# Will this change to a Trainium2 kernel pass its check?

The kernel runs 3 model parts in a row (gemma1b, dsv2, olmo1) on the 8 cores of one Trainium2 chip. It is written with Tile and Bass and kept as a source tree under src/, which a build step joins into one file. The check builds it, runs it in the instruction-level simulator with the race detector on, and compares the outputs with a reference. The source before the change passes.

## The change

~~~diff
--- a/src/gemma1b/keys.py
+++ b/src/gemma1b/keys.py
@@ -4,7 +4,7 @@
 from src.gemma1b.config import OWN, TILES
 def run(env, m, t):
     nc, lanes, c, b = env.nc, env.lanes, env.c, env.banks
-    uses = [m.xgo, m.sq, m.wk, m.kprod, m.kraw, m.ksq, m.krs, m.rs, m.ko, c.ones, c.gain, c.eps, c.cs1, b[0], b[1], b[3], b[7]]
+    uses = [m.xgo, m.sq, m.wk, m.wv, m.kprod, m.kraw, m.ksq, m.krs, m.rs, m.kvo, c.ones, c.gain, c.eps, c.cs1, *b[:4], b[7]]
     with lanes.section("gemma.keys", uses + entry.query_uses(env, m, t)) as s:
         pe, act, dve = s.pe, s.act, s.dve
         s.warm()
@@ -20,14 +20,22 @@
             last = nc.tensor.matmul(b[0][:, :OWN], c.ones[:, :], m.ksq[:, i, :], start=i == 0, stop=i == 1)
         total = pe.up(last)
         turned = entry.turn_queries(env, s, m)
+        for part in range(2):
+            for k in range(TILES):
+                last = nc.tensor.matmul(b[2][:, OWN * part : OWN * part + OWN], m.wv[:, k, 128 * part : 128 * part + 128], m.xgo[:, k, :], start=k == 0, stop=k == TILES - 1)
+        values = pe.up(last)
         shared = heads.share(nc, s, m.krs[:], b[7][:, :OWN], of_x)
-        norms.root(nc, s, m.rs[:], b[7][:, :OWN], c.eps[:, 4:5], (dve, shared), scale=1.0 / 1152)
+        first = norms.root(nc, s, m.rs[:], b[7][:, :OWN], c.eps[:, 4:5], (dve, shared), scale=1.0 / 1152)
         prod = m.kprod[:].rearrange("p (a b) t -> p a b t", a=2)
         terms = heads.products(nc, s, m.kraw, c.cs1, prod, raws)
         heads.sums(nc, s, m.kraw, prod, terms)
         root = heads.factor(nc, s, m.krs[:], b[0][:, :OWN], c.eps[:, 1:2], shared, total)
         entry.leave_queries(env, s, m, t, 0, turned)
         nc.vector.wait_ge(act.sem, root)
-        s.free(dve, dve.up(nc.vector.tensor_tensor(m.ko[:], m.kraw[:], norms.over_tiles(m.krs[:], 2), ALU.mult)), m.ko)
+        dve.up(nc.vector.tensor_tensor(m.kvo[:, 0:2, :], m.kraw[:], norms.over_tiles(m.krs[:], 2), ALU.mult))
+        nc.vector.wait_ge(act.sem, first)
+        nc.vector.wait_ge(pe.sem, values)
+        got = b[2][:, : 2 * OWN].rearrange("p (n t) -> p n t", n=2)
+        s.free(dve, dve.up(nc.vector.tensor_tensor(m.kvo[:, 2:4, :], got, norms.over_tiles(m.rs[:], 2), ALU.mult)), m.kvo)
         entry.leave_queries(env, s, m, t, 1, turned)
 
--- a/src/gemma1b/plan.py
+++ b/src/gemma1b/plan.py
@@ -17,10 +17,8 @@
     "kprod": (A + 6624, [128, 4, 48], F32),
     "ksq": (A + 7392, [128, 2, 48], BF16),
     "krs": (A + 7584, [128, 48], F32),
-    "ko": (A + 7776, [128, 2, 48], BF16),
-    "vo": (A + 7968, [128, 2, 48], BF16),
-    "kall": (A + 8160, [128, 8, 2, 48], BF16),
-    "vall": (A + 9696, [128, 8, 2, 48], BF16),
+    "kvo": (A + 7776, [128, 4, 48], BF16),
+    "kvall": (A + 8160, [128, 8, 4, 48], BF16),
     "xgo": (A + 11232, [128, 9, 48], BF16),
     "xq": (W + 69312, [128, 2, 1152], BF16),
     "sqq": (W + 73920, [128, 9, 192], BF16),
--- a/src/gemma1b/queries.py
+++ b/src/gemma1b/queries.py
@@ -1,29 +1,20 @@
-from src.common import norms
-from src.common.consts import ALU, gain
+from src.common.consts import gain
 from src.gemma1b import heads
-from src.gemma1b.config import OWN, QUERIES as Q, ROWS, TILES
+from src.gemma1b.config import QUERIES as Q, ROWS, TILES
 def run(env, m):
     nc, lanes, c, b = env.nc, env.lanes, env.c, env.banks
-    uses = [m.xgq, m.xgo, m.sqq, m.wq, m.wv, m.qprod, m.qraw, m.qsq, m.qt, m.vo, m.rs, m.rq, c.ones, c.gain, c.eps, c.csq, b[6], b[1], b[0], b[3]]
+    uses = [m.xgq, m.sqq, m.wq, m.qprod, m.qraw, m.qsq, m.qt, m.rq, c.ones, c.gain, c.eps, c.csq, b[6], b[1], b[3]]
     with lanes.section("gemma.queries", uses) as s:
         pe, act, dve = s.pe, s.act, s.dve
-        s.warm()
         ready = []
         for bank, part in ((b[6], 0), (b[1], 1)):
             for k in range(TILES):
                 last = nc.tensor.matmul(bank[:, :Q], m.wq[:, k, 128 * part : 128 * part + 128], m.xgq[:, k, :], start=k == 0, stop=k == TILES - 1)
             ready.append(pe.up(last))
         counts, raws = heads.leave(nc, s, m.qsq, m.qraw, b[6][:, :Q], b[1][:, :Q], gain(c, "gemma1b_g_qn"), ready)
-        for part in range(2):
-            for k in range(TILES):
-                last = nc.tensor.matmul(b[0][:, OWN * part : OWN * part + OWN], m.wv[:, k, 128 * part : 128 * part + 128], m.xgo[:, k, :], start=k == 0, stop=k == TILES - 1)
-        values = pe.up(last)
         prod = m.qprod[:].rearrange("p (a b) t -> p a b t", a=2)
         terms = heads.products(nc, s, m.qraw, c.csq, prod, raws)
         s.free(dve, heads.sums(nc, s, m.qt, prod, terms), m.qt)
-        nc.vector.wait_ge(pe.sem, values)
-        got = b[0][:, : 2 * OWN].rearrange("p (n t) -> p n t", n=2)
-        s.free(dve, dve.up(nc.vector.tensor_tensor(m.vo[:], got, norms.over_tiles(m.rs[:], 2), ALU.mult)), m.vo)
         for g in range(2):
             rows = slice(ROWS * g, ROWS * g + ROWS)
             for k in range(TILES):
--- a/src/gemma1b/scores.py
+++ b/src/gemma1b/scores.py
@@ -3,17 +3,17 @@
 from src.gemma1b.config import ROWS
 def run(env, m):
     nc, lanes, c, b = env.nc, env.lanes, env.c, env.banks
-    uses = [m.qt, m.rq, m.kall, m.vall, m.vt, m.v, m.sm, m.p, m.pt, m.st, c.mask1, c.ident, *b[:5]]
+    uses = [m.qt, m.rq, m.kvall, m.vt, m.v, m.sm, m.p, m.pt, m.st, c.mask1, c.ident, *b[:5]]
     with lanes.section("gemma.scores", uses) as s:
         pe, act, dve = s.pe, s.act, s.dve
         ready = []
         for g in range(2):
             for part in range(2):
-                last = nc.tensor.matmul(b[g][:ROWS, :384], m.qt[:, part, ROWS * g : ROWS * g + ROWS], m.kall[:, :, part, :], start=part == 0, stop=part == 1)
+                last = nc.tensor.matmul(b[g][:ROWS, :384], m.qt[:, part, ROWS * g : ROWS * g + ROWS], m.kvall[:, :, part, :], start=part == 0, stop=part == 1)
             ready.append(pe.up(last))
         groups = [(b[g][:ROWS, :384], c.mask1[:ROWS, g, :], m.sm[:ROWS, g, :], m.p[:ROWS, g, :], m.st[:ROWS, 2 * g : 2 * g + 2], ready[g]) for g in range(2)]
         counts = softmax.exps(nc, s, groups, lambda g: m.rq[:ROWS, g : g + 1])
-        packed = dve.up(nc.vector.tensor_copy(m.vt[:].rearrange("p n (c t) -> p c n t", c=8), m.vall[:]))
+        packed = dve.up(nc.vector.tensor_copy(m.vt[:].rearrange("p n (c t) -> p c n t", c=8), m.kvall[:, :, 2:4, :]))
         for g in range(2):
             nc.tensor.wait_ge(act.sem, counts[g])
             for i in range(3):
--- a/src/schedule.py
+++ b/src/schedule.py
@@ -55,35 +55,34 @@
     for loads in (setup.first_gains(env.ins, t), [wk]):
         stream.batch(*loads, queue=nc.scalar)
     rows = g_entry.own_rows(env.ins, g, pid), g_entry.query_rows(env.ins, g, pid)
-    stream.run(([rows[0]], setup.own_angles(env.ins, t, pid), [rows[1]], [wq], [wv], setup.query_angles(env.ins, env.c, t, pid)))
+    stream.run(([rows[0]], setup.own_angles(env.ins, t, pid), [rows[1]], [wv], [wq], setup.query_angles(env.ins, env.c, t, pid)))
     setup.identity(nc, env.lanes, env.c, t)
-    with Round(tc, [g.kall[:], g.vall[:], g.ysums0[:], g.ysums1[:], g.hall0[:], g.hall1[:], g.hallc[:]]) as r:
+    with Round(tc, [g.kvall[:], g.ysums0[:], g.ysums1[:], g.hall0[:], g.hall1[:], g.hallc[:]]) as r:
         g_entry.own(env, g, t)
         setup.fill_gains(nc, env.lanes, env.arena, env.c, t)
         setup.fill_own(nc, env.lanes, env.arena, env.c, t)
         g_keys.run(env, g, t)
-        r.gather(0, g.ko[:])
+        r.gather(0, g.kvo[:])
+        stream.sent(env.lanes)
+        stream.gate()
+        lifts = g_layer.lift_loads(env, g)
+        stream.run(([wo], [lifts[0]]))
         setup.fill_queries(nc, env.lanes, env.arena, env.c, t)
         setup.mask(nc, env.lanes, env.c, t)
         g_queries.run(env, g)
-        r.gather(1, g.vo[:])
-        stream.sent(env.lanes)
-        stream.gate()
-        lifts = g_layer.lift_loads(env, g)
-        stream.run(([wo], [lifts[0]]))
         g_scores.run(env, g)
         g_entry.residual(env, g)
         setup.load_rest(nc, env.ins, env.c, t)
         g_mix.run(env, g)
-        r.scatter(2, g.yhead0[:])
-        r.scatter(3, g.yhead1[:])
+        r.scatter(1, g.yhead0[:])
+        r.scatter(2, g.yhead1[:])
         stream.sent(env.lanes)
         stream.gate()
         stream.run(([lifts[1]], [lifts[2]], [d_layer.attention_loads(env, d)["w_lift"]]))
         g_attn_out.run(env, g)
-        r.gather(4, g.h20[:])
-        r.gather(5, g.h21[:])
-        r.gather(6, g.h2c[:])
+        r.gather(3, g.h20[:])
+        r.gather(4, g.h21[:])
+        r.gather(5, g.h2c[:])
         stream.sent(env.lanes, [g.pause, g.pause, g.pause])
         setup.fill_rest(nc, env.lanes, env.arena, env.c, t)
 def gemma_ffn(env, g, d):
~~~

## Review

The diff moves stream.sent, stream.gate and the wo load in src/schedule.py ahead of gemma queries, and merges two gathers into one of kvo. Where are sent, gate, gather, scatter, Round, fill_queries, mask, turn_queries and leave_queries defined?

~~~text
$ grep -rnE 'def (sent|gate|run|batch|gather|scatter|fill_queries|fill_own|mask|identity|turn_queries|leave_queries|query_uses|query_angles|lift_loads|section|warm|free|up|root|share)\b|class ' src
src/olmo1/mix.py:4:def run(env, m):
src/olmo1/cache.py:4:def run(env, m, chunk):
src/olmo1/token.py:3:def run(env, m):
src/gemma1b/mix.py:4:def run(env, m):
src/gemma1b/queries.py:5:def run(env, m):
src/gemma1b/layer.py:7:def lift_loads(env, m):
src/gemma1b/fold.py:4:def run(env, m, second, out):
src/gemma1b/scores.py:4:def run(env, m):
src/gemma1b/attn_out.py:4:def run(env, m):
src/gemma1b/heads.py:22:def share(nc, s, out, of_x, ready):
src/gemma1b/entry.py:31:def query_uses(env, m, t):
src/gemma1b/entry.py:33:def turn_queries(env, s, m):
src/gemma1b/entry.py:35:def leave_queries(env, s, m, t, g, turned):
src/gemma1b/keys.py:5:def run(env, m, t):
src/schedule.py:36:def run(tc, ins, outs, stack):
src/common/arena.py:5:class Arena:
src/common/stream.py:1:class Stream:
src/common/stream.py:7:    def sent(self, lanes, pause=()):
src/common/stream.py:15:    def gate(self):
src/common/stream.py:17:    def batch(self, *loads, queue=None):
src/common/stream.py:29:    def run(self, batches):
src/common/order.py:2:class Line:
src/common/order.py:5:    def up(self, ins):
src/common/order.py:9:class Section:
src/common/order.py:19:    def free(self, line, count, *tensors):
src/common/order.py:26:    def warm(self):
src/common/order.py:35:class Lanes:
src/common/order.py:40:    def section(self, name, uses):
src/common/setup.py:28:def identity(nc, lanes, c, t):
src/common/setup.py:43:def query_angles(ins, c, t, pid):
src/common/setup.py:71:def fill_own(nc, lanes, arena, c, t):
src/common/setup.py:78:def fill_queries(nc, lanes, arena, c, t):
src/common/setup.py:87:def mask(nc, lanes, c, t):
src/common/env.py:5:class Env:
src/common/exchange.py:4:class Round:
src/common/exchange.py:16:    def gather(self, i, mine, pattern="R p n t -> S p R n t"):
src/common/exchange.py:18:    def scatter(self, i, mine, pattern="R p S n t -> S p R n t"):
src/common/norms.py:8:def root(nc, s, out, bank, bias, ready, scale=1.0):
src/dsv2/latent.py:5:def run(env, m):
src/dsv2/layer.py:35:def lift_loads(env, m):
(45 lines in all)
~~~

The grep placed Round at src/common/exchange.py line 4, sent, gate and batch in src/common/stream.py, and Section in src/common/order.py. How does Round pair each gather index with a landing tile, a semaphore and a shape, given that indices 1 to 6 became 1 to 5?

~~~text
$ cat -n src/common/exchange.py | sed -n '1,60p'
1	from concourse import mybir
2	from concourse.libnrt import get_dma_mask_from_physical, logical_to_physical_core_id, PhysicalAddress
3	CHIP = [list(range(8))]
4	class Round:
5	    def __init__(self, tc, into):
6	        self.tc, self.into = tc, into
7	    def __enter__(self):
8	        self.ctx = self.tc.collective(replica_groups=CHIP, shared_outs=self.into, sems=len(self.into))
9	        self.cc = self.ctx.__enter__()
10	        return self
11	    def __exit__(self, *exc):
12	        return self.ctx.__exit__(*exc)
13	    def _send(self, i, mine, **how):
14	        count = self.cc.remote_dma_broadcast_einops(self.into[i], mine, remote_sem=self.cc.sems[i], **how)
15	        self.cc.wait_inc(self.cc.sems[i], count, acquire=[self.into[i]])
16	    def gather(self, i, mine, pattern="R p n t -> S p R n t"):
17	        self._send(i, mine, repeat=pattern)
18	    def scatter(self, i, mine, pattern="R p S n t -> S p R n t"):
19	        self._send(i, mine, rearrange=pattern)
20	    def last_send(self):
21	        return self.cc.last_trigger
22	    def to_rank0(self, i, mine, place):
23	        tc, cc, every = self.tc, self.cc, self.into[i]
24	        for arm in tc.SwitchCoreId(engines=[mybir.EngineType.Pool], n=128):
25	            rank = arm.logical % 8
26	            if rank:
27	                pid, rid, mask = _route(arm, 0)
28	                cc.remote_dma(place(rank), mine, remote_sem=cc.sems[i], pid=pid, routing_id=rid, dma_engine_mask=mask)
29	            else:
30	                phys = [logical_to_physical_core_id(arm.logical + r, arm.node_id_4) for r in range(8)]
31	                total = sum(get_dma_mask_from_physical(p, phys[0]).bit_count() for p in phys[1:])
32	                cc.wait_inc(cc.sems[i], total, acquire=[every])
33	def _route(arm, rank):
34	    phys = logical_to_physical_core_id(arm.logical - arm.logical % 8 + rank, arm.node_id_4)
35	    to = PhysicalAddress.from_phys(phys, node_id=arm.node_id_4)
36	    return to.pnc, to.rid, get_dma_mask_from_physical(int(arm) % 128, phys)
37	def on_rank0(tc, body):
38	    for arm in tc.SwitchCoreId(engines=[mybir.EngineType.SP], n=128):
39	        if arm.logical % 8 == 0:
40	            body()
~~~

Round pairs index i with into[i] and sems[i], so kvall, ysums0, ysums1, hall0, hall1, hallc match 0 to 5 in the new order. The moved stream.sent and stream.gate now follow the keys section: what do they wait on, and which engine and count?

~~~text
$ cat -n src/common/stream.py | sed -n '1,45p'
1	class Stream:
2	    DEPTH = 8
3	    def __init__(self, tc):
4	        self.tc, self.turn = tc, 0
5	        self.sems = [tc.alloc_semaphore(f"stream{i}") for i in range(self.DEPTH)]
6	        self.left, self.ticks, self.need = tc.alloc_semaphore("left"), 0, 0
7	    def sent(self, lanes, pause=()):
8	        with lanes.section("sent", list(pause[:1])) as s:
9	            s.pool.up(self.tc.nc.gpsimd.nop())
10	            for t in pause:
11	                self.tc.nc.gpsimd.wait_ge(s.pool.sem, s.pool.n)
12	                s.pool.up(self.tc.nc.gpsimd.memset(t[:], 0.0))
13	            self.tc.nc.gpsimd.nop().then_inc(self.left, 1)
14	        self.ticks += 1
15	    def gate(self):
16	        self.need = self.ticks
17	    def batch(self, *loads, queue=None):
18	        queue = queue or self.tc.nc.sync
19	        sem = self.sems[self.turn % self.DEPTH]
20	        loads = list(loads)
21	        tensors = list({id(load[0]): load[0] for load in loads}.values())
22	        with self.tc.tile_critical(name=f"load{self.turn}", done={(sem, 16 * len(loads)): [t[:] for t in tensors]}):
23	            if self.need:
24	                queue.wait_ge(self.left, self.need)
25	                self.need = 0
26	            for tensor, source, *dst in loads:
27	                queue.dma_start(dst[0] if dst else tensor[:], source).then_inc(sem, 16)
28	        self.turn += 1
29	    def run(self, batches):
30	        for loads in batches:
31	            self.batch(*loads)
32	def pieces(tensor, source, cuts, dst=None):
33	    dst = tensor[:] if dst is None else dst
34	    edges = [0, *cuts, source.shape[1]]
35	    return [(tensor, source[:, a:z, :], dst[:, a:z, :]) for a, z in zip(edges, edges[1:])]
~~~

The section uses lists in the diff changed for keys, queries and scores: how does Section in src/common/order.py order a tile, and what do free, warm and the section end wait on?

~~~text
$ cat -n src/common/order.py | sed -n '1,60p'
1	ENGINES = ("pe", "act", "dve", "pool")
2	class Line:
3	    def __init__(self, sem):
4	        self.sem, self.n = sem, 0
5	    def up(self, ins):
6	        ins.then_inc(self.sem, 1)
7	        self.n += 1
8	        return self.n
9	class Section:
10	    def __init__(self, tc, name, sems, uses):
11	        self.tc, self.name, self.uses, self.done = tc, name, list(uses), {}
12	        self.lines = {e: Line(sems[e]) for e in ENGINES}
13	        self.early = set()
14	    def __enter__(self):
15	        self.pe, self.act, self.dve, self.pool = (self.lines[e] for e in ENGINES)
16	        self.ctx = self.tc.tile_critical(name=self.name, done=self.done)
17	        self.ctx.__enter__()
18	        return self
19	    def free(self, line, count, *tensors):
20	        self.done.setdefault((line.sem, count), []).extend(t[:] for t in tensors)
21	        self.early |= {id(t) for t in tensors}
22	    def release(self, *tensors):
23	        for line in self.lines.values():
24	            if line.n:
25	                self.free(line, line.n, *tensors)
26	    def warm(self):
27	        self.pool.up(self.tc.nc.gpsimd.nop())
28	    def __exit__(self, *exc):
29	        if exc[0] is None:
30	            last = [t[:] for t in self.uses if id(t) not in self.early]
31	            for line in self.lines.values():
32	                if line.n:
33	                    self.done.setdefault((line.sem, line.n), []).extend(last)
34	        return self.ctx.__exit__(*exc)
35	class Lanes:
36	    RING = 4
37	    def __init__(self, tc):
38	        self.tc, self.turn = tc, 0
39	        self.sets = [{e: tc.alloc_semaphore(f"lane_{e}{i}") for e in ENGINES} for i in range(self.RING)]
40	    def section(self, name, uses):
41	        sems = self.sets[self.turn % self.RING]
42	        self.turn += 1
43	        return Section(self.tc, name, sems, uses)
~~~

Stream.batch rotates eight semaphores and lets the first batch after gate wait on left. Lanes rotates four semaphore sets with counts starting at zero, and warm is a Pool nop that adds to the pool line. What do fill_own, fill_queries and mask, named in src/schedule.py of the diff, use, and do they depend on the ring position?

~~~text
$ cat -n src/common/setup.py | sed -n '26,100p'
26	    t.where = nc.inline_tensor(tables.positions(), "positions32")
27	    return t
28	def identity(nc, lanes, c, t):
29	    with lanes.section("setup.ident", [c.ident, c.ident32, t.diag, t.key1]) as s:
30	        nc.vector.wait_ge(s.pool.sem, s.pool.up(nc.gpsimd.iota(t.diag[:], [[1, 128]], base=0, channel_multiplier=-1)))
31	        s.dve.up(nc.vector.tensor_scalar(c.ident[:], t.diag[:], 0.0, None, ALU.is_equal))
32	        s.dve.up(nc.vector.tensor_scalar(c.ident32[:], t.diag[:], 0.0, None, ALU.is_equal))
33	        s.pool.up(nc.gpsimd.iota(t.key1[:], [[1, 8], [8, 48]], base=0, channel_multiplier=0))
34	def first_gains(ins, t):
35	    yield t.norm, ins["gemma1b_g_a"].rearrange("(p k) -> p k", k=9)
36	    for name, (first, rows, _, _) in GAINS.items():
37	        if 0 < first < LATER:
38	            yield t.grow, ins[name].rearrange("(r d) -> r d", d=128), t.grow[first - 9 : first - 9 + rows, :]
39	def own_angles(ins, t, pid):
40	    for i, name in enumerate(("cos", "sin")):
41	        mine = ins["gemma1b_" + name].rearrange("(j c) d -> c j d", c=8)[bass.ds(pid, 1), :, :]
42	        yield t.own, mine.rearrange("o j d -> (o j) d"), t.own[:48, i, :]
43	def query_angles(ins, c, t, pid):
44	    for i, name in enumerate(("cos", "sin")):
45	        tiles = ins["gemma1b_" + name].rearrange("(s k p) d -> s p k d", s=2, p=96)
46	        yield t.query, tiles[bass.ds(pid % 2, 1), :, :, :].rearrange("o p k d -> (o p) k d"), t.query[:96, i, :, :]
47	    yield c.pos, t.where[:, bass.ds(pid * 4 + 2, 4)], c.pos[:, 2:6]
48	def load_rest(nc, ins, c, t):
49	    nc.sync.dma_start(t.turns[:], t.tables[:, :])
50	    nc.sync.dma_start(c.pos[:, 0:2], t.where[:, 0:2])
51	    for name, (first, rows, _, _) in GAINS.items():
52	        if first >= LATER:
53	            at = first - LATER
54	            nc.sync.dma_start(t.grow2[at : at + rows, :], ins[name].rearrange("(r d) -> r d", d=128))
55	    for row, name in ((92 - LATER, "olmo1_cos"), (93 - LATER, "olmo1_sin")):
56	        twice = ins[name][:, :].unsqueeze(1).to_broadcast([1, 2, 64])
57	        nc.sync.dma_start(t.grow2[row : row + 1, :].rearrange("p (r d) -> p r d", r=2), twice)
58	    for i, name in enumerate(("cos", "sin")):
59	        nc.sync.dma_start(t.cs2[:, i, :, :], ins["dsv2_" + name].rearrange("(q p) d -> p q d", p=128))
60	def gains(nc, dve, c, got, first, last):
61	    for at, count, added, factor in [*GAINS.values(), (92, 2, 0.0, 1.0)]:
62	        if first <= at < last:
63	            dve.up(nc.vector.tensor_scalar(c.gain[:, at : at + count], got[:, at - first : at - first + count], added, factor, ALU.add, ALU.mult))
64	def fill_gains(nc, lanes, arena, c, t):
65	    b = arena.banks
66	    with lanes.section("setup.gains", [c.ident, c.gain, t.grow, b[0]]) as s:
67	        count = LATER - 9
68	        rows = s.pe.up(nc.tensor.transpose(half(b[0])[:, 0:count], t.grow[:count, :], c.ident[:count, :count]))
69	        nc.vector.wait_ge(s.pe.sem, rows)
70	        gains(nc, s.dve, c, half(b[0]), 9, LATER)
71	def fill_own(nc, lanes, arena, c, t):
72	    bank = arena.banks[2]
73	    with lanes.section("setup.own", [c.ident, c.cs1, t.own, bank]) as s:
74	        for i in range(2):
75	            last = nc.tensor.transpose(half(bank)[:, 48 * i : 48 * i + 48], t.own[:48, i, :], c.ident[:48, :48])
76	        nc.vector.wait_ge(s.pe.sem, s.pe.up(last))
77	        s.dve.up(nc.vector.tensor_copy(c.cs1[:].rearrange("p a t -> p (a t)"), half(bank)[:, :96]))
78	def fill_queries(nc, lanes, arena, c, t):
79	    bank = arena.banks[2]
80	    with lanes.section("setup.queries", [c.ident, c.csq, t.query, bank]) as s:
81	        for i in range(2):
82	            for k in range(2):
83	                at = 192 * i + 96 * k
84	                last = nc.tensor.transpose(half(bank)[:, at : at + 96], t.query[:96, i, k, :], c.ident[:96, :96])
85	        nc.scalar.wait_ge(s.pe.sem, s.pe.up(last))
86	        s.act.up(nc.scalar.copy(c.csq[:].rearrange("p a t -> p (a t)"), half(bank)[:, :384]))
87	def mask(nc, lanes, c, t):
88	    with lanes.section("setup.mask", [c.mask1, c.pos, t.key1, t.late]) as s:
89	        dve = s.dve
90	        key = t.key1[:].rearrange("p c j -> p (c j)")
91	        edge = lambda i: c.pos[:, 2 + i : 3 + i]
92	        late = [dve.up(nc.vector.tensor_scalar(t.late[:, g, :], key, edge(2 * g), FAR, ALU.is_gt, ALU.mult)) for g in range(2)]
93	        early = [dve.up(nc.vector.tensor_scalar(c.mask1[:, g, :], key, edge(2 * g + 1), FAR, ALU.is_le, ALU.mult)) for g in range(2)]
94	        nc.vector.wait_ge(dve.sem, early[1])
95	        dve.up(nc.vector.tensor_tensor(c.mask1[:], c.mask1[:], t.late[:], ALU.add))
96	def fill_rest(nc, lanes, arena, c, t):
97	    b = arena.banks
98	    uses = [c.ident, c.ones32, c.weights2, c.turn32, c.turn64, c.gain, c.mask2, c.cos2, c.sin2, c.pos, t.turns, t.grow2, t.key2, t.cs2, t.cs2r, b[1], b[3]]
99	    with lanes.section("setup2", uses) as s:
100	        pe, act, dve, pool = s.pe, s.act, s.dve, s.pool
~~~

In setup.py fill_own and fill_queries both take bank 2 in sections that list it, and the keys section now lists banks 0 to 3 and 7 too. Within keys the value matmuls come straight after entry.turn_queries: which banks, tiles and engine counts do turn_queries and leave_queries use in src/gemma1b/entry.py?

~~~text
$ cat -n src/gemma1b/entry.py | sed -n '1,62p'
1	from concourse import bass
2	from src.common import norms
3	from src.common.arena import half
4	from src.common.consts import ALU, EPS
5	from src.gemma1b.config import OWN, ROWS, TILES
6	def own_rows(ins, m, pid):
7	    return m.xo, ins["gemma1b_x"].rearrange("(j c) d -> c j d", c=8)[bass.ds(pid, 1), :, :].rearrange("o j d -> (o j) d"), m.xo[:OWN, :]
8	def query_rows(ins, m, pid):
9	    mine = ins["gemma1b_x"].rearrange("(s g p) d -> s p g d", s=2, p=ROWS)[bass.ds(pid % 2, 1), :, :, :]
10	    return m.xq, mine.rearrange("o p g d -> (o p) g d"), m.xq[:ROWS, :, :]
11	def _turned(nc, s, bank, rows, tokens, ident):
12	    spread = rows.rearrange("t (p k) -> t k p", k=TILES)
13	    for k in range(TILES):
14	        last = nc.tensor.transpose(half(bank)[:, tokens * k : tokens * k + tokens], spread[:, k, :], ident)
15	    return s.pe.up(last), half(bank)[:, : tokens * TILES].rearrange("p (n t) -> p n t", n=TILES)
16	def own(env, m, t):
17	    nc, c, b = env.nc, env.c, env.banks
18	    with env.lanes.section("gemma.own", [m.xo, m.xgo, m.sq, t.norm, t.norm32, c.ident, c.ones, c.eps, b[6]]) as s:
19	        dve = s.dve
20	        nc.vector.memset(c.ones[:], 1.0)
21	        for i, value in enumerate(EPS):
22	            nc.vector.memset(c.eps[:, i : i + 1], value)
23	        full, x = _turned(nc, s, b[6], m.xo[:OWN, :], OWN, c.ident[:OWN, :OWN])
24	        got = dve.up(nc.vector.tensor_scalar(t.norm32[:], t.norm[:], 1.0, None, ALU.add))
25	        nc.vector.wait_ge(dve.sem, got)
26	        nc.vector.wait_ge(s.pe.sem, full)
27	        xg = dve.up(nc.vector.tensor_tensor(m.xgo[:], x, norms.over_tokens(t.norm32[:], OWN), ALU.mult))
28	        nc.scalar.wait_ge(dve.sem, xg)
29	        s.act.up(norms.squares(nc, m.sq[:], x))
30	        s.free(dve, xg, m.xgo, t.norm32)
31	def query_uses(env, m, t):
32	    return [m.xq, m.xgq, m.sqq, t.norm32, env.c.ident, env.banks[4], env.banks[5]]
33	def turn_queries(env, s, m):
34	    return [_turned(env.nc, s, env.banks[4 + g], m.xq[:ROWS, g, :], ROWS, env.c.ident[:ROWS, :ROWS]) for g in range(2)]
35	def leave_queries(env, s, m, t, g, turned):
36	    nc, (full, x) = env.nc, turned[g]
37	    at = slice(ROWS * g, ROWS * g + ROWS)
38	    nc.vector.wait_ge(s.pe.sem, full)
39	    xg = s.dve.up(nc.vector.tensor_tensor(m.xgq[:, :, at], x, norms.over_tokens(t.norm32[:], ROWS), ALU.mult))
40	    nc.scalar.wait_ge(s.dve.sem, xg)
41	    s.act.up(norms.squares(nc, m.sqq[:, :, at], x))
42	    if g:
43	        s.free(s.dve, xg, m.xgq)
44	def residual(env, m):
45	    nc, c, b = env.nc, env.c, env.banks
46	    with env.lanes.section("gemma.residual", [m.xo, m.xt, c.ident, b[7]]) as s:
47	        for k in range(TILES):
48	            last = nc.tensor.transpose(half(b[7])[:, 48 * k : 48 * k + 48], m.xo[:OWN, 128 * k : 128 * k + 128], c.ident[:OWN, :OWN])
49	        own = s.pe.up(last)
50	        nc.vector.wait_ge(s.pe.sem, own)
51	        s.dve.up(nc.vector.tensor_copy(m.xt[:].rearrange("p n t -> p (n t)"), half(b[7])[:, 0:432]))
~~~

turn_queries uses banks 4 and 5, so the value bank 2 does not meet it. Lanes reuses a set every fourth section, and the moved sent section gives queries the same set as keys. From tile_critical in src/common/order.py: where does the library clear or wait for the done semaphores on reuse?

~~~text
$ grep -rnE 'tile_critical|done_sem|sem_clear|clear_sem|reset_sem' lib/concourse
(library or docs, not printed)
~~~

The grep pointed to lib/concourse/tile_rust.pyi line 849 for the tile_critical declaration. What does its text say of clearing a done semaphore, and of the counts when a set is used again?

~~~text
$ cat -n lib/concourse/tile_rust.pyi | sed -n '845,924p'
(library or docs, not printed)
~~~

For tile_critical, the lines from tile_rust.pyi hold a signature with done, and nothing about clearing or reuse. The open question is how the semaphores of a section without a Pool step, after warm left queries, count when a set is used again. Which docs lines describe done and semaphore clears in a tile_critical section?

~~~text
$ grep -rnE 'done=|done sem|critical.*(clear|reset|zero)|(clear|reset|zero).*critical|`done`' docs
(library or docs, not printed)
~~~

The docs grep pointed to 02-tile.md lines 118 to 160, where counts start at the section's entry and sections may share a semaphore. What must the program do when sections share a semaphore, and which deadlock or race does the page warn of between sections, now that queries holds no Pool nop?

~~~text
$ cat -n docs/trainium-docs/programming-models/02-tile.md | sed -n '133,164p'
(library or docs, not printed)
~~~

A wo load placed ahead of queries may destroy queries inputs that share its bytes. Where does src/gemma1b/plan.py put wo, the lifts, wq, xgq, sqq, qt and kvall?

~~~text
$ cat -n src/gemma1b/plan.py | sed -n '1,75p'
1	from src.common.arena import BF16, CONST, F32, WEIGHT as W, WORK as A
2	TABLE = {
3	    "wk": (W, [128, 9, 256], BF16),
4	    "wv": (W + 4608, [128, 9, 256], BF16),
5	    "wq": (W + 9216, [128, 9, 256], BF16),
6	    "wo": (W + 13824, [128, 2, 1152], BF16),
7	    "gate": (W + 22080, [128, 9, 864], BF16),
8	    "up0": (W + 37632, [128, 7, 864], BF16),
9	    "up1": (W + 49728, [128, 2, 864], BF16),
10	    "down0": (W + 53184, [128, 7, 640], BF16),
11	    "down1": (W + 62144, [128, 7, 512], BF16),
12	    "xo": (A, [128, 1152], BF16),
13	    "xt": (A + 2304, [128, 9, 48], F32),
14	    "sq": (A + 4032, [128, 9, 48], BF16),
15	    "xg": (A + 4896, [128, 9, 48], F32),
16	    "rs": (A + 49600, [128, 48], F32),
17	    "kprod": (A + 6624, [128, 4, 48], F32),
18	    "ksq": (A + 7392, [128, 2, 48], BF16),
19	    "krs": (A + 7584, [128, 48], F32),
20	    "ko": (A + 7776, [128, 2, 48], BF16),
21	    "vo": (A + 7968, [128, 2, 48], BF16),
22	    "kall": (A + 8160, [128, 8, 2, 48], BF16),
23	    "vall": (A + 9696, [128, 8, 2, 48], BF16),
24	    "xgo": (A + 11232, [128, 9, 48], BF16),
25	    "xq": (W + 69312, [128, 2, 1152], BF16),
26	    "sqq": (W + 73920, [128, 9, 192], BF16),
27	    "xgq": (A + 20544, [128, 9, 192], BF16),
28	    "vt": (A + 47008, [128, 2, 384], BF16),
29	    "v": (A + 43168, [128, 3, 256], BF16),
30	    "qprod": (A + 15168, [128, 4, 192], F32),
31	    "qsq": (A + 18240, [128, 2, 192], BF16),
32	    "rq": (A + 19008, [128, 2], F32),
33	    "rs2": (A + 19072, [128, 48], F32),
34	    "pause": (W + 79744, [128, 1024], BF16),
35	    "qt": (A + 19776, [128, 2, 192], BF16),
36	    "sm": (A + 20544, [128, 2, 384], F32),
37	    "p": (A + 23616, [128, 2, 384], BF16),
38	    "inv": (A + 25152, [128, 192], F32),
39	    "qraw": (A + 25920, [128, 2, 192], F32),
40	    "kraw": (A + 27456, [128, 2, 48], F32),
41	    "pt": (A + 28224, [128, 3, 192], BF16),
42	    "st": (A + 29376, [128, 16], F32),
43	    "mix": (A + 29440, [128, 2, 192], BF16),
44	    "yhead0": (A + 15168, [128, 8, 5, 24], BF16),
45	    "yhead1": (A + 17088, [128, 8, 4, 24], BF16),
46	    "ysums0": (A + 49792, [128, 8, 5, 24], BF16),
47	    "ysums1": (A + 51712, [128, 8, 4, 24], BF16),
48	    "t": (A + 30208, [128, 9, 48], F32),
49	    "h20": (A + 31936, [128, 5, 32], BF16),
50	    "h21": (A + 32256, [128, 4, 32], BF16),
51	    "h2c": (A + 32512, [128, 9, 16], BF16),
52	    "x1": (A + 45280, [128, 9, 32], F32),
53	    "x1b": (CONST + 1920, [128, 9, 16], F32),
54	    "hall0": (A + 32800, [128, 8, 5, 32], BF16),
55	    "hall1": (A + 35360, [128, 8, 4, 32], BF16),
56	    "hallc": (A + 37408, [128, 8, 9, 16], BF16),
57	    "act": (A, [128, 3, 256], F32),
58	    "hida": (A + 3072, [128, 7, 256], BF16),
59	    "hidb": (A + 52096, [128, 7, 128], BF16),
60	    "parta0": (A + 6912, [128, 8, 5, 32], BF16),
61	    "parta1": (A + 9472, [128, 8, 4, 32], BF16),
62	    "partb": (A, [128, 8, 9, 16], BF16),
63	    "sumsa0": (A + 20544, [128, 8, 5, 32], BF16),
64	    "sumsa1": (A + 23104, [128, 8, 4, 32], BF16),
65	    "sumsb": (A + 49792, [128, 8, 9, 16], BF16),
66	    "fold": (A + 11520, [128, 9, 32], F32),
67	    "fsq": (A + 12672, [128, 9, 32], BF16),
68	    "nat": (A + 20736, [128, 1152], BF16),
69	}
~~~

plan.py gives wo W+13824 to W+18432, apart from wk, wv, wq, xq and sqq, and kvall ends at A+11232, where xgo begins. Still open: where the setup tiles query, key1 and late lie, since fill_queries and mask now follow the lift load; which tile lifts[0] fills; and what norms.root returns?

~~~text
$ grep -rnE '["( ](query|key1|late|csq|norm32|mask1|own|grow|pos)"( ?[:=]|,)|[( ](query|key1|late|csq|norm32|mask1)=|t\.(query|key1|late|norm32) = |^[A-Z, ]*(WEIGHT|WORK|CONST)[A-Z, ]* = |\(m\.(gate|up0|down0)\b|return s\.act\.up|def root|\bm\.(ko|vo|kall|vall)\b|"gemma1b_w' src
src/main.py:8:        "gemma1b_w_q": (None, heads), "gemma1b_w_o": (heads, None),
src/main.py:9:        "gemma1b_w_gate": columns, "gemma1b_w_up": columns, "gemma1b_w_down": rows,
src/gemma1b/queries.py:7:    uses = [m.xgq, m.xgo, m.sqq, m.wq, m.wv, m.qprod, m.qraw, m.qsq, m.qt, m.vo, m.rs, m.rq, c.ones, c.gain, c.eps, c.csq, b[6], b[1], b[0], b[3]]
src/gemma1b/queries.py:26:        s.free(dve, dve.up(nc.vector.tensor_tensor(m.vo[:], got, norms.over_tiles(m.rs[:], 2), ALU.mult)), m.vo)
src/gemma1b/layer.py:9:    return (m.gate, rows(env, "w_gate")), (m.up0, up[:, :LATE, :]), (m.up1, up[:, LATE:, :])
src/gemma1b/layer.py:14:    for t, columns in ((m.down0, slice(0, 128 * SPLIT)), (m.down1, slice(128 * SPLIT, WIDTH))):
src/gemma1b/layer.py:15:        down = env.ins["gemma1b_w_down"][:, columns]
src/gemma1b/ffn.py:38:    with lanes.section("gemma.lower", [m.hidb, (m.down0, m.down1)[first // SPLIT], (m.down0, m.down1)[(last - 1) // SPLIT], m.partb, *b[3 : 3 + min(3, last - first)]]) as s:
src/gemma1b/scores.py:6:    uses = [m.qt, m.rq, m.kall, m.vall, m.vt, m.v, m.sm, m.p, m.pt, m.st, c.mask1, c.ident, *b[:5]]
src/gemma1b/scores.py:12:                last = nc.tensor.matmul(b[g][:ROWS, :384], m.qt[:, part, ROWS * g : ROWS * g + ROWS], m.kall[:, :, part, :], start=part == 0, stop=part == 1)
src/gemma1b/scores.py:16:        packed = dve.up(nc.vector.tensor_copy(m.vt[:].rearrange("p n (c t) -> p c n t", c=8), m.vall[:]))
src/gemma1b/keys.py:7:    uses = [m.xgo, m.sq, m.wk, m.kprod, m.kraw, m.ksq, m.krs, m.rs, m.ko, c.ones, c.gain, c.eps, c.cs1, b[0], b[1], b[3], b[7]]
src/gemma1b/keys.py:31:        s.free(dve, dve.up(nc.vector.tensor_tensor(m.ko[:], m.kraw[:], norms.over_tiles(m.krs[:], 2), ALU.mult)), m.ko)
src/common/arena.py:4:CONST, WORK, WEIGHT, END = 0, 7616, 61696, 212800
src/common/setup.py:9:    "grow": (AT, [128, 128], BF16),
src/common/setup.py:11:    "norm32": (AT + 11552, [128, 9], F32),
src/common/setup.py:12:    "key1": (AT + 256, [128, 8, 48], I32),
src/common/setup.py:14:    "late": (AT + 8448, [128, 2, 384], BF16),
src/common/setup.py:15:    "own": (AT + 3328, [128, 2, 128], BF16),
src/common/setup.py:16:    "query": (AT + 7424, [128, 2, 2, 128], BF16),
src/common/consts.py:21:    "mask1": (CONST + 1920, [128, 2, 384], BF16),
src/common/consts.py:25:    "pos": (CONST + 5504, [128, 6], F32),
src/common/consts.py:30:    "csq": (CONST + 5728, [128, 2, 192], BF16),
src/common/softmax.py:25:    return s.act.up(nc.scalar.activation(out, out, ACT.Exp, scale=-1.0))
src/common/norms.py:8:def root(nc, s, out, bank, bias, ready, scale=1.0):
src/common/norms.py:13:    return s.act.up(nc.scalar.activation(out, out, ACT.Exp, scale=-0.5))
src/dsv2/layer.py:37:    for name, tensors in (("w_gate", (m.gate0, m.gate1)), ("w_up", (m.up0, m.up1))):
src/dsv2/layer.py:43:    for i, t in enumerate((m.down0, m.down1)):
src/dsv2/ffn.py:9:    for t in (m.down0, m.down1):
src/dsv2/ffn.py:14:        *(lambda i, k, w=w: w[k // 8][:, 684 * (k % 8) + 128 * i : 684 * (k % 8) + 128 * i + 128] for w in ((m.gate0, m.gate1), (m.up0, m.up1))),
src/dsv2/ffn.py:21:        lambda n, k: (m.down0, m.down1)[n // SPLIT][:, k, 128 * (n % SPLIT) : 128 * (n % SPLIT) + 128],
src/dsv2/ffn.py:41:            products(b[1 + i][:, :n], i, slice(0, 1), (m.up0, m.up1))
src/dsv2/ffn.py:42:        ups = [pe.up(products(b[1 + i][:, :n], i, slice(1, 2), (m.up0, m.up1))) for i in tiles]
src/dsv2/ffn.py:71:    parts, downs = (m.partb0, m.partb1), (m.down0, m.down1)
~~~

norms.py line 13 shows that root returns an ACT count, layer.py line 9 that the first lift is gate, and setup.py lines 9 to 16 put query, key1 and late at offsets from AT, whose value those lines did not show. Left open is that base against gate at W+22080. Does the changed kernel pass the check?

## Verdict

1. The change computes values in keys, sends kvo once and issues wo and gate ahead of queries.
2. Landing: exchange.py 13-19 pairs into[i] with sems[i]; kvall, ysums0, ysums1, hall0, hall1, hallc match indices 0 to 5. kvall takes 8*4*48*2 = 3072 bytes, A+8160 to A+11232, where xgo begins.
3. Bank 2: setup.py 73-84 lists it in fill_own and fill_queries, and keys now lists it, so order.py 29-33 and the Tile page order them. entry.py 34 uses banks 4 and 5 inside keys.
4. Values: DVE waits for the PE count values and the ACT count first; norms.py 13 returns an ACT count. kvo is freed at the later DVE count, after both writes.
5. Semaphores: order.py 41 gives queries the set of keys, since sent now precedes it. For a semaphore listed in done=, the Tile page holds this core's increments back until the section before has its full count and shifts the section's own waits by the count at entry, so no false meeting is expected. The lost warm takes a Pool nop and its Pool count out of queries.
6. Gate: stream.py 13 and 24 make wo wait for left. wk, wv, wq and the query angles are issued before it, so no cycle shows.
7. Bytes: wo, W+13824 to W+18432, misses wq, xq and sqq. gate, W+22080 to W+37632, would destroy query or key1 if AT lay there. AT was not read: the weightiest risk, still open, but likely clear because setup tiles are still used after the lifts load. Likely passes.

Forecast: passes.

## The check

~~~text
tile_stack_gemma1b_dsv2_olmo1.py: 48 modules, 1896 lines
Relative error of output 0 in the simulator: 4.982e-03
Relative error of output 1 in the simulator: 6.575e-03
Relative error of output 2 in the simulator: 7.438e-03
1 passed
~~~

## What the pass rests on

The changed kernel passed with relative errors up to 7.438e-03. The value product on DVE reads bank 2 after a wait on the PE count values, the candidate for the removal. Which other PE counts does DVE wait for in keys.py, and does one of them lie at or beyond values?

~~~text
$ cat -n src/gemma1b/keys.py | sed -n '1,45p'
1	from src.common import norms
2	from src.common.consts import ALU, gain
3	from src.gemma1b import entry, heads
4	from src.gemma1b.config import OWN, TILES
5	def run(env, m, t):
6	    nc, lanes, c, b = env.nc, env.lanes, env.c, env.banks
7	    uses = [m.xgo, m.sq, m.wk, m.wv, m.kprod, m.kraw, m.ksq, m.krs, m.rs, m.kvo, c.ones, c.gain, c.eps, c.cs1, *b[:4], b[7]]
8	    with lanes.section("gemma.keys", uses + entry.query_uses(env, m, t)) as s:
9	        pe, act, dve = s.pe, s.act, s.dve
10	        s.warm()
11	        ready = []
12	        for bank, part in ((b[1], 0), (b[3], 1)):
13	            for k in range(TILES):
14	                last = nc.tensor.matmul(bank[:, :OWN], m.wk[:, k, 128 * part : 128 * part + 128], m.xgo[:, k, :], start=k == 0, stop=k == TILES - 1)
15	            ready.append(pe.up(last))
16	        counts, raws = heads.leave(nc, s, m.ksq, m.kraw, b[1][:, :OWN], b[3][:, :OWN], gain(c, "gemma1b_g_kn"), ready)
17	        of_x = pe.up(norms.total(nc, c.ones, b[7][:, :OWN], lambda k: m.sq[:, k, :], TILES))
18	        for i in range(2):
19	            nc.tensor.wait_ge(act.sem, counts[i])
20	            last = nc.tensor.matmul(b[0][:, :OWN], c.ones[:, :], m.ksq[:, i, :], start=i == 0, stop=i == 1)
21	        total = pe.up(last)
22	        turned = entry.turn_queries(env, s, m)
23	        for part in range(2):
24	            for k in range(TILES):
25	                last = nc.tensor.matmul(b[2][:, OWN * part : OWN * part + OWN], m.wv[:, k, 128 * part : 128 * part + 128], m.xgo[:, k, :], start=k == 0, stop=k == TILES - 1)
26	        values = pe.up(last)
27	        shared = heads.share(nc, s, m.krs[:], b[7][:, :OWN], of_x)
28	        first = norms.root(nc, s, m.rs[:], b[7][:, :OWN], c.eps[:, 4:5], (dve, shared), scale=1.0 / 1152)
29	        prod = m.kprod[:].rearrange("p (a b) t -> p a b t", a=2)
30	        terms = heads.products(nc, s, m.kraw, c.cs1, prod, raws)
31	        heads.sums(nc, s, m.kraw, prod, terms)
32	        root = heads.factor(nc, s, m.krs[:], b[0][:, :OWN], c.eps[:, 1:2], shared, total)
33	        entry.leave_queries(env, s, m, t, 0, turned)
34	        nc.vector.wait_ge(act.sem, root)
35	        dve.up(nc.vector.tensor_tensor(m.kvo[:, 0:2, :], m.kraw[:], norms.over_tiles(m.krs[:], 2), ALU.mult))
36	        nc.vector.wait_ge(act.sem, first)
37	        nc.vector.wait_ge(pe.sem, values)
38	        got = b[2][:, : 2 * OWN].rearrange("p (n t) -> p n t", n=2)
39	        s.free(dve, dve.up(nc.vector.tensor_tensor(m.kvo[:, 2:4, :], got, norms.over_tiles(m.rs[:], 2), ALU.mult)), m.kvo)
40	        entry.leave_queries(env, s, m, t, 1, turned)
~~~

Do share, products, sums and factor in src/gemma1b/heads.py make DVE or ACT wait for a PE count that would also cover the value matmuls?

~~~text
$ cat -n src/gemma1b/heads.py | sed -n '1,60p'
1	from src.common.consts import ACT, ALU
2	from src.common.norms import root
3	SHARE = 256 * 1e-6 / 1152
4	def leave(nc, s, sq, raw, lo, hi, gains, ready):
5	    squared, raws = [], []
6	    for i, bank in enumerate((lo, hi)):
7	        nc.scalar.wait_ge(s.pe.sem, ready[i])
8	        squared.append(s.act.up(nc.scalar.activation(sq[:, i, :], bank, ACT.Square)))
9	        raws.append(s.act.up(nc.scalar.activation(raw[:, i, :], bank, ACT.Copy, scale=gains[:, i : i + 1])))
10	    return squared, raws
11	def products(nc, s, raw, cs, prod, counts):
12	    dve, out = s.dve, []
13	    for half, other in ((0, 1), (1, 0)):
14	        nc.vector.wait_ge(s.act.sem, counts[half])
15	        dve.up(nc.vector.tensor_tensor(prod[:, half, half, :], raw[:, half, :], cs[:, 0, :], ALU.mult))
16	        out.append(dve.up(nc.vector.tensor_tensor(prod[:, other, half, :], raw[:, half, :], cs[:, 1, :], ALU.mult)))
17	    return out[1] - 1, out[1]
18	def sums(nc, s, out, prod, counts):
19	    nc.vector.wait_ge(s.dve.sem, counts[1])
20	    s.dve.up(nc.vector.tensor_tensor(out[:, 0, :], prod[:, 0, 0, :], prod[:, 0, 1, :], ALU.subtract))
21	    return s.dve.up(nc.vector.tensor_tensor(out[:, 1, :], prod[:, 1, 1, :], prod[:, 1, 0, :], ALU.add))
22	def share(nc, s, out, of_x, ready):
23	    nc.vector.wait_ge(s.pe.sem, ready)
24	    return s.dve.up(nc.vector.tensor_scalar(out, of_x, SHARE, None, ALU.mult))
25	def factor(nc, s, out, of_head, bias, shared, ready):
26	    nc.vector.wait_ge(s.dve.sem, shared)
27	    nc.vector.wait_ge(s.pe.sem, ready)
28	    both = s.dve.up(nc.vector.tensor_tensor(out, out, of_head, ALU.add))
29	    return root(nc, s, out, out, bias, (s.dve, both))
~~~

The lines show that DVE waits for of_x, total and the first turned count before the value product, and all are issued on PE before values, so none covers the value matmuls. keys.py line 37 is the wait that does. Does the kernel fail without it, and with which message?

Line 37 of keys.py makes DVE wait until PE has finished the eighteen value matmuls into bank 2, before line 39 reads that bank into kvo. The PE counts are 1 and 2 for ready, 3 for of_x, 4 for total, 5 and 6 for turned, and 7 for values. Without line 37, DVE waits before line 39 for 5 at most, and the ACT counts first and root rest on no PE count beyond 4. The read of bank 2 then has no order with the matmuls, and the race detector should report a data race.

~~~diff
--- a/src/gemma1b/keys.py
+++ b/src/gemma1b/keys.py
@@ -34,7 +34,6 @@
         nc.vector.wait_ge(act.sem, root)
         dve.up(nc.vector.tensor_tensor(m.kvo[:, 0:2, :], m.kraw[:], norms.over_tiles(m.krs[:], 2), ALU.mult))
         nc.vector.wait_ge(act.sem, first)
-        nc.vector.wait_ge(pe.sem, values)
         got = b[2][:, : 2 * OWN].rearrange("p (n t) -> p n t", n=2)
         s.free(dve, dve.up(nc.vector.tensor_tensor(m.kvo[:, 2:4, :], got, norms.over_tiles(m.rs[:], 2), ALU.mult)), m.kvo)
         entry.leave_queries(env, s, m, t, 1, turned)
~~~

The build should pass and the race detector should stop the run with a RaceCondition on bank 2, between a matmul of line 25 and the DVE read of line 39. A stale or unwritten bank read is the less likely message.

~~~text
tile_stack_gemma1b_dsv2_olmo1.py: 48 modules, 1895 lines
E   concourse.bass_interp.WorkerRaceCondition: Worker process crashed during simulation: 1 (exit code 1), 2 (exit code 1), 3 (exit code 1), 4 (exit code 1), 5 (exit code 1), 6 (exit code 1), 7 (exit code 1), 8 (exit code 1)
E   Worker 1 raised bass_rust.PsumBankConflict: PSUM bank conflict (core 0): DVE READ(bank2) and the earlier PE WRITE(bank2) both use PSUM bank 2, partitions 0-31, and nothing orders them: the earlier instruction is PE instruction #77 and engine DVE is only synchronized with PE instructions through #50. Two engines may not access one 2048-byte PSUM bank within the same 32-partition quadrant at the same time, reads included and whether or not their bytes overlap (here partitions 0-127 on PE and 0-127 on DVE): the bank is one single-ported RAM per partition and the hardware does not arbitrate. On trn2 the NEFF runs to completion and NRT reports TRAINIUM_NC_ERROR_TYPE_PSUM_COLLISION (NRT_EXEC_COMPLETED_WITH_ERR, code 1004), a colliding read can return corrupted data and a colliding Activation or DVE write is mostly dropped; measured for every pairing of a PE write, an Activation read or write and a DVE read or write in one block, clean across quadrants and across banks. Order the two with a semaphore wait, or put them on different banks. (neuron-cc's scheduler fences such pairs, in a pa
E   Prior Instruction I-472 :  PE Matmult out=[dt.float32@bank2_set+48:[[512, 128], [1, 48]]] in=[dt.bfloat16@timed_kernel/gemma_xgo_130_set+384:[[432, 128], [1, 48]], dt.bfloat16@timed_kernel/gemma_wv_112_set+2176:[[2304, 128], [1, 128]]] start_tensor_calc=False stop_tensor_calc=True tile_size=(128, 128) tile_position=(0, 0)  update:S[lane_pe0]++1 layer=timed_kernel
E   Current Instruction I-502 : DVE TensorTensor wait:S[lane_act0]>=6 out=[dt.bfloat16@timed_kernel/gemma_kvo_128_set+96:[[192, 128], [1, 96]]] in=[dt.float32@bank2_set:[[512, 128], [1, 96]], dt.float32@timed_kernel/gemma_rs_124_set:[[48, 128], [0, 2], [1, 48]]] op=AluOpType.mult  update:S[lane_dve0]++1 layer=timed_kernel
E   Prior WRITE AP: PhysicalAccessPattern(ap=[[512, 128], [1, 48]], offset=48, dtype=dt.float32, dynamic_ap_info=None, memref='bank2', memsetref='bank2_set', shape_register=None, bass_ap=None)
E   Current READ AP: PhysicalAccessPattern(ap=[[512, 128], [1, 96]], offset=0, dtype=dt.float32, dynamic_ap_info=None, memref='bank2', memsetref='bank2_set', shape_register=None, bass_ap=None)
E   Prior Instruction Traceback:
E     File "test_sim_stack_gemma1b_dsv2_olmo1.py", line 1161, in test_tile_stack_gemma1b_dsv2_olmo1
E       _rtest()
E     File "test_sim_stack_gemma1b_dsv2_olmo1.py", line 867, in test_tile_stack_gemma1b_dsv2_olmo1
E       _ret = tile_stack_gemma1b_dsv2_olmo1_kernel(tc, ins, outs)
E     File "src/main.py:17, in tile_stack_gemma1b_dsv2_olmo1_kernel
E       schedule__run(tc, {name: ap for name, ap in ins.items()}, outs, stack)
E     File "src/schedule.py:44, in schedule__run
E       schedule__gemma_attention(env, g, d, t)
E     File "src/schedule.py:64, in schedule__gemma_attention
E       gemma1b_keys__run(env, g, t)
E     File "src/gemma1b/keys.py:25, in gemma1b_keys__run
E       last = nc.tensor.matmul(b[2][:, gemma1b_config__OWN * part : gemma1b_config__OWN * part + gemma1b_config__OWN], m.wv[:, k, 128 * part : 128 * part + 128], m.xgo[:, k, :], start=k == 0, stop=k == gemma1b_config__TILES - 1)
E   Current Instruction Traceback:
E     File "test_sim_stack_gemma1b_dsv2_olmo1.py", line 1161, in test_tile_stack_gemma1b_dsv2_olmo1
E       _rtest()
E     File "test_sim_stack_gemma1b_dsv2_olmo1.py", line 867, in test_tile_stack_gemma1b_dsv2_olmo1
E       _ret = tile_stack_gemma1b_dsv2_olmo1_kernel(tc, ins, outs)
E     File "src/main.py:17, in tile_stack_gemma1b_dsv2_olmo1_kernel
E       schedule__run(tc, {name: ap for name, ap in ins.items()}, outs, stack)
E     File "src/schedule.py:44, in schedule__run
E       schedule__gemma_attention(env, g, d, t)
E     File "src/schedule.py:64, in schedule__gemma_attention
E       gemma1b_keys__run(env, g, t)
E     File "src/gemma1b/keys.py:38, in gemma1b_keys__run
E       s.free(dve, dve.up(nc.vector.tensor_tensor(m.kvo[:, 2:4, :], got, common_norms__over_tiles(m.rs[:], 2), common_consts__ALU.mult)), m.kvo)
E   (The other workers' errors are in this exception's `raised`, and on stderr.)
1 failed
~~~

## Why

In src/gemma1b/keys.py the value matmuls of line 25 write bank 2, and the last of them raises the PE count to 7, values. Of DVE's waits on PE before line 39 reads the bank into kvo, line 37 alone reaches that count; the others end at 5, the first turned count. The changed kernel passed. With line 37 removed, worker 1 raised PsumBankConflict on bank 2: DVE was synchronized with PE through #50, and the matmul was #77. The runs do not isolate the moved gate, the earlier wo and gate loads or the merged gather. Before and after the change, the DVE read of the value bank followed a wait on the count of the last value matmul, and the changed kernel failed without that wait.

Read before the verdict: src/common/exchange.py:1-60, src/common/stream.py:1-45, src/common/order.py:1-60, src/common/setup.py:26-100, src/gemma1b/entry.py:1-62, lib/concourse/tile_rust.pyi:845-924, docs/trainium-docs/programming-models/02-tile.md:133-164, src/gemma1b/plan.py:1-75.
